# Will this change to a Trainium2 kernel pass its check?

The kernel runs 3 model parts in a row (switch, bloom560, glmedge) on the 8 cores of one Trainium2 chip. It is written with Tile and Bass and kept as a source tree under src/, which a build step joins into one file. The check builds it, runs it in the instruction-level simulator with the race detector on, and compares the outputs with a reference. The source before the change passes.

## The change

~~~diff
--- a/src/glmedge/mlp.py
+++ b/src/glmedge/mlp.py
@@ -66,7 +66,7 @@
         for m in range(FT):
             k.dve.wait(nc.tensor, hid[m // 4])
             last = nc.tensor.matmul(a.bank(BANKS[n]), a.hid3[:, m, :], a.wd3[:, m, 512 * n : 512 * n + 512], start=False, stop=m == FT - 1)
-        eng, c, copy = (nc.vector, k.dve, nc.vector.tensor_copy) if n % 2 else (nc.scalar, k.act, nc.scalar.copy)
+        eng, c, copy = (nc.scalar, k.act, nc.scalar.copy) if n % 2 else (nc.vector, k.dve, nc.vector.tensor_copy)
         pe.wait(eng, pe(last))
         c(copy((a.part3_1 if n // 2 else a.part3_0)[:, 512 * (n % 2) : 512 * (n % 2) + 512], a.bank(BANKS[n])))
         if n == 1:
@@ -78,7 +78,7 @@
     for n in range(2):
         cols, out = slice(512 * n, 512 * n + 512), a.bank(BANKS[2 * half + n])[0:16, :]
         tick = pe(nc.tensor.matmul(out, a.same16[:], parts[:, cols], start=True, stop=True))
-        eng, c, copy = (nc.vector, k.dve, nc.vector.tensor_copy) if n % 2 else (nc.scalar, k.act, nc.scalar.copy)
+        eng, c, copy = (nc.scalar, k.act, nc.scalar.copy) if n % 2 else (nc.vector, k.dve, nc.vector.tensor_copy)
         pe.wait(eng, tick)
         c(copy(y2[0:16, cols], out))
     return tick
--- a/src/glmedge/sections.py
+++ b/src/glmedge/sections.py
@@ -10,7 +10,7 @@
         dve="ps gate3 hid3 part3_1",
     ):
         k.nc.scalar.preload_act_table_set("silu_and_others")
-        touched = touch(k, pe="w3g own3 y1b", act="x4 gate3 part3_0", spare=4)
+        touched = touch(k, pe="w3g own3 y1b", act="x4 gate3", dve="part3_0", spare=4)
         mlp.residual(k)
         warm(k, 3, 5)
         turned = mlp.turn(k)
@@ -19,7 +19,7 @@
         mlp.down(k, mlp.gate_up(k, turned, touched))
 def finish(k):
     with section(k, "glm_sum", pe="ps same16 parts3_0 parts3_1 zeros", act="ps zeros y2_1", dve="ps y2_1"):
-        touch(k, pe="same16", act="y2_0", spare=4)
+        touch(k, pe="same16", dve="y2_0", spare=4)
         warm(k, 3, 2)
         mlp.add_up(k, 0)
         finished(k, k.act, "y2_0")
--- a/src/switch/sections.py
+++ b/src/switch/sections.py
@@ -82,8 +82,9 @@
         queries = qkv.queries(k, 0, first_q, on_act=True)
         k.dve.wait(nc.vector, sides)
         own = qkv.own(k, 0, queries)
-        first_v = qkv.values(k, 0, qkv.project_v(k, 0, x, range(2, 4)), ones)
-        keys.append(qkv.keys(k, 1, second_k, on_act=False))
+        first_v = qkv.project_v(k, 0, x, range(2, 4))
+        keys.append(qkv.keys(k, 1, second_k, on_act=True))
+        first_v = qkv.values(k, 0, first_v, ones)
         for ticket in got_b:
             nc.vector.wait_ge(*ticket)
         k.pool.wait(nc.vector, zeros)
~~~

## Review

The diff swaps the copy engines in src/glmedge/mlp.py by n % 2. The question is which semaphores, banks and tiles the loop around line 66 uses, and what follows each copy, namely the n == 1 branch cut off at the end of the first hunk.

~~~text
$ cat -n src/glmedge/mlp.py | sed -n '28,100p'
28	    nc, a, act = k.nc, k.a, k.act
29	    ticks = []
30	    for half, bank in enumerate((5, 6)):
31	        out = a.bank(bank, dtype=BF)[:, 0:512]
32	        for t in range(4):
33	            last = nc.tensor.transpose(out[:, 128 * t : 128 * t + 128], a.x4n[:, 4 * half + t :: KT], a.ident[:])
34	        k.pe.wait(nc.scalar, k.pe(last))
35	        ticks.append(act(nc.scalar.copy(a.x4[:, 4 * half : 4 * half + 4, :], out.rearrange("p (k r) -> p k r", k=4))))
36	    return ticks
37	def gate_up(k, turned, touched):
38	    nc, a, pe, v, s, dve, act = k.nc, k.a, k.pe, k.nc.vector, k.nc.scalar, k.dve, k.act
39	    hid = a.hid3[:].rearrange("p m t -> p (m t)")
40	    ticks = []
41	    for i, w in enumerate((a.w3g, a.w3u)):
42	        for first, n in ((0, 4), (4, 2)):
43	            if first:
44	                k.dve.wait(nc.tensor, touched)
45	            for m in range(first, first + n):
46	                out = a.bank(3 + 2 * i + first // 4)[:, 128 * (m % 4) : 128 * (m % 4) + 128]
47	                for t in range(KT):
48	                    act.wait(nc.tensor, turned[i or t // 4])
49	                    last = nc.tensor.matmul(out, w[:, 0, t, 128 * m : 128 * m + 128], a.x4[:, t, :], start=t == 0, stop=t == KT - 1)
50	            tick = pe(last)
51	            pe.wait(v if i else s, tick)
52	            lo, hi = 128 * first, 128 * (first + n)
53	            if i == 0:
54	                gate = act(s.activation(a.gate3[:, lo:hi], a.bank(3 + first // 4)[:, 0 : hi - lo], ACTF.Silu))
55	            else:
56	                act.wait(v, gate)
57	                ticks.append(dve(v.tensor_tensor(hid[:, lo:hi], a.gate3[:, lo:hi], a.bank(5 + first // 4)[:, 0 : hi - lo], op=ALU.mult)))
58	    return ticks
59	def residual(k):
60	    a = k.a
61	    for n in range(4):
62	        k.nc.tensor.matmul(a.bank(BANKS[n]), a.own3[0:32, :], a.y1b[0:32, 512 * (n % 2) : 512 * (n % 2) + 512], start=True, stop=False)
63	def down(k, hid):
64	    nc, a, pe = k.nc, k.a, k.pe
65	    for n in range(4):
66	        for m in range(FT):
67	            k.dve.wait(nc.tensor, hid[m // 4])
68	            last = nc.tensor.matmul(a.bank(BANKS[n]), a.hid3[:, m, :], a.wd3[:, m, 512 * n : 512 * n + 512], start=False, stop=m == FT - 1)
69	        eng, c, copy = (nc.vector, k.dve, nc.vector.tensor_copy) if n % 2 else (nc.scalar, k.act, nc.scalar.copy)
70	        pe.wait(eng, pe(last))
71	        c(copy((a.part3_1 if n // 2 else a.part3_0)[:, 512 * (n % 2) : 512 * (n % 2) + 512], a.bank(BANKS[n])))
72	        if n == 1:
73	            finished(k, k.act, "part3_0")
74	            finished(k, k.dve, "part3_0")
75	def add_up(k, half):
76	    nc, a, pe = k.nc, k.a, k.pe
77	    parts, y2 = ((a.parts3_0, a.y2_0), (a.parts3_1, a.y2_1))[half]
78	    for n in range(2):
79	        cols, out = slice(512 * n, 512 * n + 512), a.bank(BANKS[2 * half + n])[0:16, :]
80	        tick = pe(nc.tensor.matmul(out, a.same16[:], parts[:, cols], start=True, stop=True))
81	        eng, c, copy = (nc.vector, k.dve, nc.vector.tensor_copy) if n % 2 else (nc.scalar, k.act, nc.scalar.copy)
82	        pe.wait(eng, tick)
83	        c(copy(y2[0:16, cols], out))
84	    return tick
~~~

After n == 1, lines 73 and 74 post part3_0 on both act and dve, so that tile's completion covers both engines; the later copies into part3_1 swap as well. From the second diff file: which tiles does the glm section list per engine, what does touch receive, and which finished calls and waits close part3_1 and y2?

~~~text
$ cat -n src/glmedge/sections.py | sed -n '1,50p'
1	from src.common.order import finished, section
2	from src.common.stream import rest
3	from src.common.warm import touch, warm
4	from src.glmedge import mlp
5	def feed(k):
6	    with section(
7	        k, "glm_mlp",
8	        pe="ps w3g w3u x4n x4 own3 y1b hid3 wd3 zeros ident",
9	        act="ps zeros gate3 part3_1 x4",
10	        dve="ps gate3 hid3 part3_1",
11	    ):
12	        k.nc.scalar.preload_act_table_set("silu_and_others")
13	        touched = touch(k, pe="w3g own3 y1b", act="x4 gate3 part3_0", spare=4)
14	        mlp.residual(k)
15	        warm(k, 3, 5)
16	        turned = mlp.turn(k)
17	        k.pe.wait(k.nc.sync, k.pe.n)
18	        warm(k, 3, 3)
19	        mlp.down(k, mlp.gate_up(k, turned, touched))
20	def finish(k):
21	    with section(k, "glm_sum", pe="ps same16 parts3_0 parts3_1 zeros", act="ps zeros y2_1", dve="ps y2_1"):
22	        touch(k, pe="same16", act="y2_0", spare=4)
23	        warm(k, 3, 2)
24	        mlp.add_up(k, 0)
25	        finished(k, k.act, "y2_0")
26	        finished(k, k.dve, "y2_0")
27	        mlp.add_up(k, 1)
28	        rest(k, "part3_1")
~~~

part3_0 and y2_0 are absent from the section lists; touch and finished name them instead; part3_1 and y2_1 stand under both act and dve. The change adds a dve argument to touch, imported from src/common/warm.py at line 3. How does touch treat act and dve tiles, what does it write in bank or tile, and what does it return?

~~~text
$ cat -n src/common/warm.py | sed -n '1,50p'
1	from src.common.kernel import ACTF
2	def warm(k, bank, n):
3	    out = k.a.bank(bank) if isinstance(bank, int) else bank
4	    for _ in range(n):
5	        k.nc.tensor.matmul(out, k.a.zeros[:, 0:128], k.a.zeros[:], start=True, stop=True)
6	def touch(k, pe="", act="", dve="", bank=7, spare=6):
7	    nc, column = k.nc, k.a.first_column
8	    for name in pe.split():
9	        nc.tensor.matmul(k.a.bank(bank)[0:1, 0:1], column(name), k.a.zeros[:, 0:1], start=True, stop=True)
10	    for names, eng, c, row in ((act, nc.scalar, k.act, 0), (dve, nc.vector, k.dve, 32)):
11	        cells = [column(name) for name in names.split()] + [k.a.bank(spare)[row : row + 1, 0:1]]
12	        for cell in cells:
13	            rows = slice(0, 128) if cell.shape[0] == 128 else slice(row, row + 1)
14	            last = eng.activation(cell, k.a.zeros[rows, 0:1], ACTF.Copy) if eng is nc.scalar else eng.memset(cell, 0.0)
15	        c.wait(eng, c(last))
16	    return k.dve.n
~~~

Both glm blocks open with section, which src/glmedge/sections.py imports together with finished from src/common/order.py at line 1. What do section and finished do with the names of the tiles, and what orders a first touch of a tile by one engine against a write by another engine?

~~~text
$ cat -n src/common/order.py | sed -n '1,80p'
1	from contextlib import contextmanager
2	class Counter:
3	    def __init__(self, tc, name, engine):
4	        self.sem, self.engine, self.n = tc.alloc_semaphore(name), engine, 0
5	        self.seen = {}
6	    def __call__(self, ins, by=1):
7	        ins.then_inc(self.sem, by)
8	        self.n += by
9	        return self.n
10	    def wait(self, engine, tick):
11	        if tick > self.seen.get(engine, 0):
12	            engine.wait_ge(self.sem, tick)
13	            self.seen[engine] = tick
14	    def reset(self):
15	        self.n, self.seen = 0, {}
16	def finished(k, counter, *names):
17	    k.early.setdefault((counter.sem, counter.n), []).extend(getattr(k.a, x)[:] for x in names)
18	@contextmanager
19	def section(k, name, **uses):
20	    counters = dict(pe=k.pe, act=k.act, dve=k.dve, pool=k.pool)
21	    for c in counters.values():
22	        c.reset()
23	    k.stream.reset()
24	    k.early, done = {}, {}
25	    with k.tc.tile_critical(name=name, done=done):
26	        yield
27	        for which, names in uses.items():
28	            c = counters[which]
29	            assert c.n, (name, which)
30	            done.setdefault((c.sem, c.n), []).extend(getattr(k.a, x)[:] for x in names.split())
31	        for key, tensors in (*k.early.items(), *k.stream.done.items()):
32	            done.setdefault(key, []).extend(tensors)
~~~

section lists completion tiles by engine counter, and touch adds one increment on act and one on dve, so in the glm sections the dve count after touch stays 1. touch writes the first column of each tile named for act or dve, by activation or memset; the column comes from first_column. Following first_column, part3_0 and y2_0 from the diff: where are these tiles declared, sized and read, and what are the BANKS?

~~~text
$ grep -rnE 'first_column|part3_0|part3_1|y2_0|y2_1|BANKS =|parts3_0|def touch|touch\(k' src
src/bloom560/sections.py:18:        touch(k, pe="comb", act="z2t", dve="y0b z2")
src/bloom560/sections.py:31:        touch(k, pe="wqkv2", act="qa2 vt2 v2 p2", dve="k2 qb2 s2 mix2")
src/bloom560/sections.py:50:        touch(k, pe="wo2 wu2_0 wu2_3 wu2_6 wu2_2 wu2_7 wd2_0 wd2_1", act="hid2", dve="z3 h3t")
src/switch/sections.py:109:        touch(k, pe="wo1", act="sent", dve="h1", bank=6, spare=5)
src/switch/sections.py:125:        touch(k, pe="compact", act="hc relu1", dve="hid1")
src/schedule.py:10:    y2 = Blocks(k, [(a.y2_0, a.y2all_0, slice(0, 1024)), (a.y2_1, a.y2all_1, slice(1024, 2048))], k.outs[2])
src/schedule.py:32:        exchange(k, [(a.parts3_0[:], a.part3_0[:]), (a.parts3_1[:], a.part3_1[:])], rearrange="R (S j) f -> S (R j) f", sizes=dict(j=16))
src/common/warm.py:6:def touch(k, pe="", act="", dve="", bank=7, spare=6):
src/common/warm.py:7:    nc, column = k.nc, k.a.first_column
src/common/arena.py:26:    def first_column(self, name):
src/common/stream.py:23:    k.stream.load(getattr(k.a, name), k.a.first_column(name)[0:1, :], k.ins["bloom560_b_o"][0:1].unsqueeze(0))
src/glmedge/sections.py:9:        act="ps zeros gate3 part3_1 x4",
src/glmedge/sections.py:10:        dve="ps gate3 hid3 part3_1",
src/glmedge/sections.py:13:        touched = touch(k, pe="w3g own3 y1b", act="x4 gate3 part3_0", spare=4)
src/glmedge/sections.py:21:    with section(k, "glm_sum", pe="ps same16 parts3_0 parts3_1 zeros", act="ps zeros y2_1", dve="ps y2_1"):
src/glmedge/sections.py:22:        touch(k, pe="same16", act="y2_0", spare=4)
src/glmedge/sections.py:25:        finished(k, k.act, "y2_0")
src/glmedge/sections.py:26:        finished(k, k.dve, "y2_0")
src/glmedge/sections.py:28:        rest(k, "part3_1")
src/glmedge/mlp.py:6:BANKS = (0, 1, 2, 7)
src/glmedge/mlp.py:71:        c(copy((a.part3_1 if n // 2 else a.part3_0)[:, 512 * (n % 2) : 512 * (n % 2) + 512], a.bank(BANKS[n])))
src/glmedge/mlp.py:73:            finished(k, k.act, "part3_0")
src/glmedge/mlp.py:74:            finished(k, k.dve, "part3_0")
src/glmedge/mlp.py:77:    parts, y2 = ((a.parts3_0, a.y2_0), (a.parts3_1, a.y2_1))[half]
src/glmedge/plan.py:5:    **stack(A0 + 22_016, ("part3_0", [1024], BF), ("part3_1", [1024], BF), ("parts3_0", [1024], BF), ("parts3_1", [1024], BF)),
src/glmedge/plan.py:7:    **stack(WU2 + 24_576, ("y2all_0", [1024], BF), ("y2all_1", [1024], BF), ("y2_0", [1024], BF), ("y2_1", [1024], BF)),
~~~

The lines give BANKS as 0, 1, 2, 7 and place part3_0 at A0 + 22,016 and y2_0 in the stack from WU2 + 24,576; the earlier occupants are not shown. From the third file of the diff: what orders project_v, keys with on_act, and values in src/switch/sections.py, and which waits and touches stand before them on scalar, vector and tensor?

~~~text
$ cat -n src/switch/sections.py | sed -n '46,112p'
46	        route.load_gates(k)
47	        columns.direct(k, a.gm1, "switch_g_m", 6)
48	        load.load_expert(k, "gate")
49	        load.load_expert(k, "up")
50	        x.square(4)
51	        k.dve.wait(nc.vector, gain)
52	        x.out(0, 1)
53	        x.square(5)
54	        x.rstd(2)
55	        x.out(0, 0)
56	        x.out(0, 2)
57	        landed(nc.tensor, got_w[qkv.K])
58	        first_k = qkv.project(k, qkv.K, 0, x)
59	        landed(nc.tensor, got_w[qkv.Q])
60	        first_q = qkv.project(k, qkv.Q, 0, x)
61	        x.square(6)
62	        x.square(7)
63	        x.rstd(3)
64	        for i in range(4, 8):
65	            x.scale(i)
66	            if i % 2:
67	                x.turn(i // 2)
68	        k.dve.wait(nc.gpsimd, k.dve.n)
69	        ones = k.pool(nc.gpsimd.memset(a.v1[:, :, :, 64:65], 1.0))
70	        late = constants.build(k)
71	        zeros = k.pool(nc.gpsimd.memset(a.mix1[:], 0.0))
72	        bloom_load.load_qkv(k, prepare.zero(k))
73	        bloom_load.load_vectors(k)
74	        columns.load_turned(k)
75	        keys = [qkv.keys(k, 0, first_k, on_act=True)]
76	        for b in range(3):
77	            x.out(1, b)
78	        landed(nc.tensor, got_w[qkv.V])
79	        keys[0][0].wait(nc.tensor, keys[0][1])
80	        qkv.project_v(k, 0, x, range(2))
81	        second_k = qkv.project(k, qkv.K, 1, x)
82	        queries = qkv.queries(k, 0, first_q, on_act=True)
83	        k.dve.wait(nc.vector, sides)
84	        own = qkv.own(k, 0, queries)
85	        first_v = qkv.values(k, 0, qkv.project_v(k, 0, x, range(2, 4)), ones)
86	        keys.append(qkv.keys(k, 1, second_k, on_act=False))
87	        for ticket in got_b:
88	            nc.vector.wait_ge(*ticket)
89	        k.pool.wait(nc.vector, zeros)
90	        k.pool.wait(nc.scalar, zeros)
91	        k.pool.wait(nc.tensor, late)
92	        attention.Attention(k, x, ones, {0: [*keys, (k.dve, own)], 1: [(k.act, first_v)]}).run()
93	def dispatch(k):
94	    a = k.a
95	    with section(
96	        k, "switch_dispatch",
97	        pe="ps ident selg compact xo got1 wo1 sel h1 zeros below mown mexp ones mall blocks nrowb",
98	        act="ps zeros junk_s rr h1",
99	        dve="ps gown gownf mown rank sel pos16 selg gall mall mine mexp nrow nrowb cnt ncmax row16 same16 counti gm1 gm1f val compact count comb expand h1 rr",
100	    ):
101	        route.sender(k)
102	        route.counts(k)
103	        finished(k, k.dve, "flag")
104	        constants.build_rows(k)
105	        k.dve(k.nc.vector.tensor_copy(a.gm1f[:], a.gm1[:]))
106	        outproj.begin(k)
107	        rest(k, "mix1")
108	        bloom_load.load_up(k, (0, 1))
109	        touch(k, pe="wo1", act="sent", dve="h1", bank=6, spare=5)
110	        warm(k, 6, 3)
111	        ticks = outproj.project(k)
112	        outproj.select(k, ticks)
~~~

Line 92 takes first_v as an act ticket and keys as pairs of counter and tick, and the change issues keys on act ahead of values. Following qkv from line 85: which banks do project, project_v, queries, own, keys and values use, which waits stand in each, and what does on_act alter in waits and in the returned pair?

~~~text
$ cat -n src/switch/qkv.py | sed -n '1,80p'
1	import concourse.bass as bass
2	from src.common.kernel import ACTF
3	from src.switch.config import KT
4	Q, K, V = range(3)
5	def natural(half):
6	    return half.rearrange("p (i t q) -> p t q i", i=4, q=32)
7	def tiles(half, back=False):
8	    x = half.rearrange("p (t u) -> p t u", t=4)
9	    return (x[:, :, ::-1] if back else x).rearrange("p t (q i) -> p t q i", i=4)
10	def load_w(k, names):
11	    a, ins = k.a, k.ins
12	    return {m: k.stream.load(a.w_raw, a.w_raw[:, m, :, :], ins[f"switch_w_{'qkv'[m]}"][:, :].rearrange("(p k) c -> p k c", p=128)) for m in names}
13	def heads(k, m, t):
14	    return k.a.w_raw[:, m, t, bass.ds(k.half_t * 64, 128)]
15	def project(k, m, n, tokens):
16	    nc, a = k.nc, k.a
17	    for t in range(KT):
18	        tokens.wait(nc.tensor, "out", n, t)
19	        last = nc.tensor.matmul(a.bank({Q: 6, K: 2}[m] + n), heads(k, m, t), a.h1t[:, t, 512 * n : 512 * n + 512], start=t == 0, stop=t == KT - 1)
20	    return k.pe(last)
21	def keys(k, n, projected, on_act):
22	    nc, out, in_ = k.nc, tiles(k.a.k1[:, 512 * n : 512 * n + 512]), natural(k.a.bank(2 + n))
23	    eng, c, copy = (nc.scalar, k.act, nc.scalar.copy) if on_act else (nc.vector, k.dve, nc.vector.tensor_copy)
24	    k.pe.wait(eng, projected)
25	    return c, c(copy(out, in_))
26	def queries(k, n, projected, on_act):
27	    nc, out, in_ = k.nc, tiles(k.a.qf1[:, 512 * n : 512 * n + 512], back=True), natural(k.a.bank(6 + n))
28	    eng, c = (nc.scalar, k.act) if on_act else (nc.vector, k.dve)
29	    k.pe.wait(eng, projected)
30	    return c, c(eng.activation(out, in_, ACTF.Copy, scale=0.125) if on_act else eng.tensor_scalar_mul(out, in_, 0.125))
31	def own(k, n, ready):
32	    cols = slice(512 * n, 512 * n + 512)
33	    ready[0].wait(k.nc.vector, ready[1])
34	    return k.dve(k.nc.vector.tensor_scalar_mul(k.a.qa1[:, cols], k.a.qf1[:, cols], k.a.sides[:, 0:1]))
35	def shared(k):
36	    return k.dve(k.nc.vector.tensor_scalar_mul(k.a.qb1[:], k.a.qf1[:, bass.ds(k.half * 512, 512)], k.a.sides[:, 1:2]))
37	VALUES = (2, 5)
38	def project_v(k, n, tokens, parts):
39	    nc, a = k.nc, k.a
40	    for i in parts:
41	        at = 512 * n + 128 * i
42	        for t in range(KT):
43	            tokens.wait(nc.tensor, "out", n, t)
44	            last = nc.tensor.matmul(a.bank(VALUES[n])[:, 128 * i : 128 * i + 128], a.h1t[:, t, at : at + 128], heads(k, V, t), start=t == 0, stop=t == KT - 1)
45	    return k.pe(last)
46	def values(k, n, projected, ones):
47	    a, s = k.a, k.nc.scalar
48	    k.pe.wait(s, projected)
49	    k.pool.wait(s, ones)
50	    v = a.bank(VALUES[n]).rearrange("p (i c) -> p i c", i=4)
51	    for head, at in ((0, k.half_s * 64), (1, 64 - k.half_s * 64)):
52	        last = s.copy(a.v1[:, 4 * n : 4 * n + 4, head, 0:64], v[:, :, bass.ds(at, 64)])
53	    return k.act(last)
~~~

Keys on act waits for second_k, values waits for the project_v tick and ones, and both name act; the change issues keys ahead of values, so the order on scalar is keys then values. One read of bank 3 moves from vector to scalar. From the Attention call at line 92: where does tensor use k1, and after which waits?

~~~text
$ grep -rnE 'bank|wait|k1|def |ready|first|k\.dve|k\.act' src/switch/attention.py
7:    def __init__(self, k, tokens, ones, ready):
10:        self.key, self.v = a.k1, a.v1
12:        self.tokens, self.ones, self.ready = tokens, ones, ready
13:    def first_v(self):
15:    def second_v(self):
17:    def second_q(self):
20:        self.ready[4] = [(k.dve, qkv.own(k, 1, tick))]
21:    def shared_q(self):
22:        self.ready[8] = [(self.k.dve, qkv.shared(self.k))]
23:    def score(self, u):
24:        for counter, tick in self.ready.get(u, ()):
25:            counter.wait(self.k.nc.tensor, tick)
27:    def turn(self, u, *only):
29:            self.k.act.wait(self.k.nc.tensor, self.v1)
31:    def mix(self, u):
33:            self.k.act.wait(self.k.nc.tensor, self.v1)
35:    def q(self, head, tile):
37:    def bias(self, head, tile, n):
40:    def weights(self, p, j):
42:    def sent(self, g, i, n, turned, on_act):
48:    def run(self):
50:            (1, "score"): self.first_v, (2, "score"): self.second_v, (3, "score"): self.second_q, (6, "mix"): self.shared_q,
53:    def __init__(self, tile, at):
55:    def __getitem__(self, key):
58:    def rearrange(self, pattern, **sizes):
~~~

score makes tensor wait for each pair that ready holds for its unit, so keys on act and own on dve are both waited before the score of unit 0; the base class run is not shown. From tile_critical in src/common/order.py line 25: where does the library order the first access of each tile per engine inside such a section?

~~~text
$ grep -rnE 'tile_critical|critical' lib/concourse/tile.py
(library or docs, not printed)
~~~

The matches in lib/concourse/tile.py mention critical sections, among others at lines 1967 and 2653, but show no definition of tile_critical, so the ordering of first accesses is not shown. From the pages: which engine waits for the release or the earlier accesses of a tile at the start of a tile_critical section?

~~~text
$ grep -rnE 'tile_critical.*(wait|first|engine|done|entry|tile)|[Cc]ritical section.*(wait|first|engine|done|entr)|first (access|instruction|touch|use).*(critical|engine|tile|wait)' docs
(library or docs, not printed)
~~~

docs/trainium-docs/programming-models/02-tile.md lines 118 to 140 describe a body between whose own instructions Tile puts no waits, even on one engine, and, for a section without done=, default entry waits by engine. Following line 140, the form with done used by src/common/order.py line 25: which accesses does each engine wait for at entry, and which waits rest with the body?

~~~text
$ cat -n docs/trainium-docs/programming-models/02-tile.md | sed -n '116,176p'
(library or docs, not printed)
~~~

In a section with done=, Tile holds a body instruction behind prior work on whatever tensors it uses, while the order of the body's instructions among themselves is left to the kernel's waits and drains. Hence touch's own wait orders the dve memset before the dve copy. On act, keys no longer makes vector wait for second_k. From the Attention base class at line 92: which banks and pe waits come first for tensor, scalar and vector in its run?

~~~text
$ grep -rnE 'class |def (run|score|mix|turn|exp|soft|bias|step|unit)|self\.(score|mix)\(|bank\(|pe\.wait|dve\.wait|act\.wait|\.wait\(|nc\.vector' src/common/attention.py
grep: src/common/attention.py: No such file or directory
~~~

That path does not exist, so the Attention base class is not shown; its run and the first vector waits after line 91 of src/switch/sections.py stay open. The other hazards are settled from lines read: completion ticks, touch order and PE waits.

## Verdict

1. The change swaps scalar and vector for the copies in down and add_up, moves the part3_0 and y2_0 touches to dve, moves the second keys to act and issues it before values. 2. Completion: src/glmedge/mlp.py 73-74 and src/glmedge/sections.py 25-26 list both counters after both copies; part3_1 and y2_1 stand under act and dve at lines 9, 10 and 21. 3. Touch overwrite: the memset of column 0 precedes the n = 0 copy, now also on vector; src/common/warm.py 15 waits for the last write. The act list in finish keeps its spare cell (line 11), so it is not empty. 4. Count: touch still adds one dve increment (line 15), so touched keeps its value for the wait at mlp.py 44. The page on critical sections says that, with done=, Tile holds a body instruction behind prior work on the tensors it uses, which covers scalar's untouched halves. 5. Bank 3: keys (src/switch/qkv.py 24) waits for second_k on scalar; attention.py 24-25 waits for the returned act pair on tensor. Tensor order is unchanged, and neither keys nor values makes tensor wait before it issues, so no cycle appears. 6. values still waits for its projection and ones, and returns an act tick, as line 92 expects. 7. Open: vector no longer waits for second_k before attention, and the base run was not read. This weighs most; score waits likely cover it. Outcome: passes.

Forecast: passes.

## The check

~~~text
tile_stack_switch_bloom560_glmedge.py: 40 modules, 1743 lines
Relative error of output 0 in the simulator: 4.140e-03
Relative error of output 1 in the simulator: 6.874e-03
Relative error of output 2 in the simulator: 7.981e-03
1 passed
~~~

## What the pass rests on

The check passed, with three relative errors between 4.140e-03 and 7.981e-03. From the finished lines 73 and 74 in src/glmedge/mlp.py: what reads part3_0 after the section, at src/schedule.py line 32, and does anything there besides the listed ticks order that read after the vector copy of n = 0?

~~~text
$ cat -n src/schedule.py | sed -n '1,50p'
1	from src.bloom560 import sections as bloom
2	from src.common.exchange import Blocks, Rows, exchange, on_rank0
3	from src.glmedge import sections as glm
4	from src.switch import sections as switch
5	from src.switch.fallback import fallback, read_flag
6	HEADS, ROWS = "R p S t -> S p R t", "R (S j) a f -> S (R j) a f"
7	def run(k):
8	    a = k.a
9	    y0, y1 = Rows(k, a.y0b, k.outs[0]), Rows(k, a.y1b, k.outs[1])
10	    y2 = Blocks(k, [(a.y2_0, a.y2all_0, slice(0, 1024)), (a.y2_1, a.y2all_1, slice(1024, 2048))], k.outs[2])
11	    with k.tc.manual_schedule():
12	        switch.attend(k)
13	        exchange(k, [(a.got1[:], a.mix1[:])], rearrange=HEADS)
14	        switch.dispatch(k)
15	        exchange(k, [(a.sent_in[:], a.sent[:])], rearrange=ROWS, sizes=dict(j=16))
16	        flag = read_flag(k)
17	        switch.expert(k)
18	        exchange(k, [(a.back_in[:], a.back[:])], rearrange=ROWS, sizes=dict(j=16))
19	        fallback(k, flag)
20	        bloom.begin(k)
21	        halves = enumerate((a.zall2_0, a.zall2_1))
22	        exchange(k, [(out[:].rearrange("p r k t -> p r (k t)"), a.z2t[:, c, :, :].rearrange("p k t -> p (k t)")) for c, out in halves], repeat="R p f -> S p R f")
23	        bloom.attend(k)
24	        y0.own()
25	        exchange(k, [(a.got2[:], a.mix2[:])], rearrange=HEADS)
26	        y0.send()
27	        bloom.feed(k)
28	        exchange(k, [(a.x4n[:], a.z4[1:32:2, :])], repeat="R j f -> S (R j) f")
29	        y1.send()
30	        glm.feed(k)
31	        on_rank0(k, lambda: (y0.store(), y1.own()))
32	        exchange(k, [(a.parts3_0[:], a.part3_0[:]), (a.parts3_1[:], a.part3_1[:])], rearrange="R (S j) f -> S (R j) f", sizes=dict(j=16))
33	        glm.finish(k)
34	        y2.own()
35	        on_rank0(k, y1.store)
36	        y2.send()
37	        on_rank0(k, y2.store)
~~~

Line 32 sends part3_0 and part3_1 through one exchange call, imported from src/common/exchange.py at line 2; whether a tick of part3_1 also covers part3_0 is not shown. Does exchange issue one send for each pair, in order?

~~~text
$ grep -rnE . src/common/exchange.py
1:from concourse import mybir
2:from concourse.replica_groups import get_cc_xor_peer_info
3:from src.common.arena import BF
4:from src.common.kernel import CORES
5:def exchange(k, parts, **pattern):
6:    sent = k.nc.gpsimd.remote_dma_broadcast_local_sem_inc * len(parts)
7:    with k.tc.collective(replica_groups=CORES, shared_outs=[out for out, _ in parts], sems=len(parts) + 1) as cc:
8:        for (out, in_), sem in zip(parts, cc.sems):
9:            inc = cc.remote_dma_broadcast_einops(out, in_, remote_sem=sem, local_sem=cc.sems[-1], **pattern)
10:            cc.wait_inc(sem, inc, acquire=[out])
11:        cc.wait_inc(cc.sems[-1], sent, acquire_for_writing=[in_ for _, in_ in parts], block_collective=True)
12:def on_rank0(k, work):
13:    for arm in k.tc.SwitchCoreId([mybir.EngineType.SP], n=128):
14:        if arm.logical % 8 == 0:
15:            work()
16:def to_rank0(k, moves):
17:    tc = k.tc
18:    with tc.collective(replica_groups=CORES, shared_outs=[every for _, every, _ in moves], sems=len(moves), stream=moves[0][0].tensor.name) as cc:
19:        for arm in tc.SwitchCoreId([mybir.EngineType.Pool], n=128):
20:            rank = arm.logical % 8
21:            if rank:
22:                peer = get_cc_xor_peer_info(arm.logical, rank, node_id_4=arm.node_id_4)
23:                route = dict(pid=peer.peer_pid, routing_id=peer.peer_routing_id, dma_engine_mask=peer.peer_dma_mask)
24:                for (part, _, place), sem in zip(moves, cc.sems):
25:                    cc.remote_dma(place(rank), part, remote_sem=sem, **route)
26:                continue
27:            cc.wait_entry_barrier(synchronizes=[])
28:            masks = [get_cc_xor_peer_info(arm.logical ^ r, r, node_id_4=arm.node_id_4).peer_dma_mask for r in range(1, 8)]
29:            for (_, every, _), sem in zip(moves, cc.sems):
30:                cc.wait_inc(sem, sum(mask.bit_count() for mask in masks), acquire=[every])
31:class Rows:
32:    def __init__(self, k, tile, out):
33:        self.k, self.tile = k, tile
34:        self.every = k.nc.dram_tensor(f"{tile.name}_all", [8, 128, tile.shape[1]], BF)
35:        self.rows = out[:, :].rearrange("(b r j) f -> b r j f", b=4, r=8)
36:    def own(self):
37:        self.k.nc.sync.dma_start(out=self.rows[:, 0, :, :], in_=self.tile[:])
38:    def send(self):
39:        to_rank0(self.k, [(self.tile[:], self.every[:, :, :], lambda rank: self.every[rank, :, :])])
40:    def store(self):
(55 lines in all)
~~~

exchange issues one remote_dma_broadcast_einops per pair at lines 8 and 9 of src/common/exchange.py, part3_0 first, with no source wait of its own there; the waiting engine was not shown. The question is whether the dve completion of part3_0 at line 74 of src/glmedge/mlp.py is what holds the send behind the vector copy.

The finished line for k.dve lists part3_0 at the tick of the vector copy of n = 0, which the change moved there from scalar and which writes columns 0 to 511. Of the two copies into part3_0, the act tick covers only the scalar copy of n = 1, and scalar never waits for that vector copy in down. Without the line, Tile takes part3_0 as finished at the act tick, so the remote broadcast may read the first half with nothing ordering it after the vector copy.

~~~diff
--- a/src/glmedge/mlp.py
+++ b/src/glmedge/mlp.py
@@ -71,7 +71,6 @@
         c(copy((a.part3_1 if n // 2 else a.part3_0)[:, 512 * (n % 2) : 512 * (n % 2) + 512], a.bank(BANKS[n])))
         if n == 1:
             finished(k, k.act, "part3_0")
-            finished(k, k.dve, "part3_0")
 def add_up(k, half):
     nc, a, pe = k.nc, k.a, k.pe
     parts, y2 = ((a.parts3_0, a.y2_0), (a.parts3_1, a.y2_1))[half]
~~~

A data race: the race detector should report a RaceCondition between the vector copy of n = 0 into part3_0 and the remote broadcast that reads part3_0 in the exchange after glm_mlp.

~~~text
tile_stack_switch_bloom560_glmedge.py: 40 modules, 1742 lines
E   concourse.bass_interp.WorkerRaceCondition: Worker process crashed during simulation: 2 (exit code 1)
E   Worker 2 raised bass_rust.RaceCondition: Single-core race (core 1)
E   READ(timed_kernel/part3_0_238) without proper synchronization with prior op WRITE(timed_kernel/part3_0_238) which is DVE instruction #267, but this READ is only synchronized with DVE instructions through #266.
E   Prior Instruction I-3600 : DVE TensorCopy wait:S[pe]>=177 out=[dt.bfloat16@timed_kernel/part3_0_238_set:[[1024, 128], [1, 512]]] in=[dt.float32@ps_set:[[4096, 128], [1, 512]]]  update:S[dve]++1 layer=timed_kernel
E   Current Instruction I-3712 :  PL RemoteDMABroadcastHostgenTriggerAnt wait:S[monotonic_255]>=R[Pool_monotonic_255_cnt] out=[dt.bfloat16@timed_kernel/parts3_0_240_set:[[1024, 128], [1, 1024]]] in=[dt.bfloat16@timed_kernel/part3_0_238_set:[[1024, 128], [1, 1024]]] contiguous_bytes=2048 remote_sem=128 remote_sem_name=collective_7_88 local_sem_update=SyncUpdate(sync_type='semaphore', id=122, ant_name='collective_1_88', update_mode='sem-add-imm', update_value=16, update_reg=None) src_stride_d=4194304 src_stride_i=262144 src_stride_j=0 dst_stride_s=4194304 dst_stride_i=262144 dst_stride_j=0 dim_i=16 dim_j=1 dst_shared=False cce=0 cce_dtype=0 replica_group_size=8 port_peer_only=False  layer=timed_kernel
E   Prior WRITE AP: PhysicalAccessPattern(ap=[[1024, 128], [1, 512]], offset=0, dtype=dt.bfloat16, dynamic_ap_info=None, memref='timed_kernel/part3_0_238', memsetref='timed_kernel/part3_0_238_set', shape_register=None, bass_ap=None)
E   Current READ AP: PhysicalAccessPattern(ap=[[1024, 16], [1, 1024]], offset=0, dtype=dt.bfloat16, dynamic_ap_info=None, memref='timed_kernel/part3_0_238', memsetref='timed_kernel/part3_0_238_set', shape_register=None, bass_ap=None)
E   Shadow view of prior WRITE:1916
E   Shadow view of current READ:1937
E   Prior Instruction Traceback:
E     File "test_sim_stack_switch_bloom560_glmedge.py", line 1161, in test_tile_stack_switch_bloom560_glmedge
E       _rtest()
E     File "test_sim_stack_switch_bloom560_glmedge.py", line 867, in test_tile_stack_switch_bloom560_glmedge
E       _ret = tile_stack_switch_bloom560_glmedge_kernel(tc, ins, outs)
E     File "src/main.py:29, in tile_stack_switch_bloom560_glmedge_kernel
E       schedule__run(k)
E     File "src/schedule.py:30, in schedule__run
E       glmedge_sections__feed(k)
E     File "src/glmedge/sections.py:19, in glmedge_sections__feed
E       glmedge_mlp__down(k, glmedge_mlp__gate_up(k, turned, touched))
E     File "src/glmedge/mlp.py:71, in glmedge_mlp__down
E       c(copy((a.part3_1 if n // 2 else a.part3_0)[:, 512 * (n % 2) : 512 * (n % 2) + 512], a.bank(glmedge_mlp__BANKS[n])))
E   Current Instruction Traceback:
E     File "test_sim_stack_switch_bloom560_glmedge.py", line 1161, in test_tile_stack_switch_bloom560_glmedge
E       _rtest()
E     File "test_sim_stack_switch_bloom560_glmedge.py", line 867, in test_tile_stack_switch_bloom560_glmedge
E       _ret = tile_stack_switch_bloom560_glmedge_kernel(tc, ins, outs)
E     File "src/main.py:29, in tile_stack_switch_bloom560_glmedge_kernel
E       schedule__run(k)
E     File "src/schedule.py:32, in schedule__run
E       common_exchange__exchange(k, [(a.parts3_0[:], a.part3_0[:]), (a.parts3_1[:], a.part3_1[:])], rearrange="R (S j) f -> S (R j) f", sizes=dict(j=16))
E     File "src/common/exchange.py:9, in common_exchange__exchange
E       inc = cc.remote_dma_broadcast_einops(out, in_, remote_sem=sem, local_sem=cc.sems[-1], **pattern)
E     File "concourse/tile.py", line 989, in remote_dma_broadcast_einops
E     File "concourse/bass.py", line 830, in remote_dma_broadcast_einops
E   caused by RuntimeError: in instruction I-3712: OpDebugInfo(OpDebugInfoData { op_name: None, tensorizer_id: None, filename: Some("tile_stack_switch_bloom560_glmedge.py"), lineno: Some(139), bass_funcname: Some("common_exchange__exchange"), kernel_name: Some("test_tile_stack_switch_bloom560_glmedge:timed_kernel"), 
1 failed
~~~

## Why

In src/glmedge/mlp.py the change gives the first half of part3_0 to vector and the second to scalar. Lines 73 and 74 list part3_0 at both the act and the dve tick, so either assignment is covered before the exchange at line 32 of src/schedule.py sends the tile. The changed kernel passed. With line 74 removed and line 73 kept, the race detector raised RaceCondition: the remote broadcast on PL read part3_0 while synchronized with DVE only through instruction 266, and the vector copy was 267. The runs do not isolate the moved touches, the y2_0 copies, or the second keys moved to scalar ahead of values. In these runs part3_0, written half by each of two engines, held with both engines' ticks listed and raced with the vector tick left out.

Read before the verdict: src/glmedge/mlp.py:28-100, src/glmedge/sections.py:1-50, src/common/warm.py:1-50, src/common/order.py:1-80, src/switch/sections.py:46-112, src/switch/qkv.py:1-80, docs/trainium-docs/programming-models/02-tile.md:116-176.
